# Will this change to a Trainium2 kernel pass its check?

The kernel runs 3 model parts in a row (wan, longf, mobilellm) on the 8 cores of one Trainium2 chip. It is written with Tile and Bass and kept as a source tree under src/, which a build step joins into one file. The check builds it, runs it in the instruction-level simulator with the race detector on, and compares the outputs with a reference. The source before the change passes.

## The change

~~~diff
--- a/src/common/order.py
+++ b/src/common/order.py
@@ -5,10 +5,12 @@
 def chain(*stages):
     for s in stages:
         yield from s
-def first(n, stage):
-    for _ in range(n):
-        next(stage, None)
-        yield
+def play(*steps):
+    for stage, n in steps:
+        if n is None:
+            drain(stage)
+        for _ in range(n or 0):
+            next(stage, None)
 def along(main, *lanes):
     owed = [0.0] * len(lanes)
     for step, _ in enumerate(main):
--- a/src/common/residual.py
+++ b/src/common/residual.py
@@ -1,20 +1,22 @@
 LAG = 3
 def share_and_add(ctx, name, part_buf, recv_buf, chunks, product, finish, ahead, add):
-    net, lines, sent = ctx.net, ctx.net.pair_lines(chunks), []
+    net, lines, sent, late = ctx.net, ctx.net.pair_lines(chunks), [], None
+    def send(c, ps):
+        part, recv = ctx.arena.next(part_buf), ctx.arena.next(recv_buf)
+        finish(c, part, ps)
+        sent.append((recv, net.swap(f"{name}.{c}", recv, part, lines[c])))
+        ahead(c, part)
     def join(c):
         recv, t = sent[c]
         net.land(t, ctx.nc.vector)
         add(c, recv)
         net.retire(f"{name}.{c}", ctx.nc.vector)
-    for c in range(chunks):
-        part, recv = ctx.arena.next(part_buf), ctx.arena.next(recv_buf)
-        finish(c, part, product(c))
-        sent.append((recv, net.swap(f"{name}.{c}", recv, part, lines[c])))
-        ahead(c, part)
-        if c >= LAG:
-            join(c - LAG)
-        yield
-    for c in range(max(0, chunks - LAG), chunks):
-        join(c)
+    for c in range(chunks + 1 + LAG):
+        ps = product(c) if c < chunks else None
+        if late is not None:
+            send(c - 1, late)
+        late = ps
+        if c > LAG:
+            join(c - LAG - 1)
         yield
 
--- a/src/wan/attention.py
+++ b/src/wan/attention.py
@@ -4,7 +4,7 @@
 from src.common.types import F32
 from src.common.vectors import wide
 from src.wan.config import HEADS, T
-S, TR, AV = (4, 6), (3,), (2,)
+S, TR, AV = (4, 6), (3,), (1, 2)
 def attend(ctx, keys, values, mix):
     nc, a, vec = ctx.nc, ctx.arena, ctx.vecs["wan"]
     q, rq, ps, p, pT, st, out = a["qT"], a["rq"], {}, {}, {}, {}, {}
@@ -27,7 +27,10 @@
         if j == 0:
             out[g] = ctx.banks.take(AV, (128, 4, 128), F32)
         accumulate(nc, out[g][:, j, :], [(v[:, 128 * i:128 * i + 128], pT[u][:, b, :]) for b, v in enumerate(values)])
+    def keep(u):
+        t, i = divmod(u, HEADS)
         if i in (3, 5):
-            nc.vector.tensor_add(mix[t][:, 4 * g:4 * g + j + 1, :], out[g][:, 0:j + 1, :], wide(vec.col("b_v", 4 * g, j + 1), 128))
-    yield from pipeline(2 * HEADS, (0, scores), (1, weights), (2, turn), (3, sums))
+            g, n = i // 4, i % 4 + 1
+            nc.vector.tensor_add(mix[t][:, 4 * g:4 * g + n, :], out[g][:, 0:n, :], wide(vec.col("b_v", 4 * g, n), 128))
+    yield from pipeline(2 * HEADS, (0, scores), (1, weights), (2, turn), (3, sums), (4, keep))
 
--- a/src/wan/cross.py
+++ b/src/wan/cross.py
@@ -4,26 +4,35 @@
 from src.common.tables import LN_EXP
 from src.common.types import ACT, ALU, AXIS, F32
 from src.common.vectors import wide
-from src.wan.config import KT
-from src.wan.proj import query_scale, row_sums
+from src.wan.config import HEADS, KT
+from src.wan.proj import query_scale
 S, TR, AV, ACC = (4, 5, 6, 7), (3,), (2,), (0, 1)
 def queries(ctx, t, xb, cq, stat, stat_in):
     nc, a, vec = ctx.nc, ctx.arena, ctx.vecs["wan"]
-    sq = a.next("csq")
-    for g, n in ((0, 4), (1, 2)):
-        ps = ctx.banks.take(ACC, (128, n, 128), F32)
+    sq, ps = a.next("csq"), {}
+    def products(g, n):
+        ps[g] = ctx.banks.take(ACC, (128, n, 128), F32)
         for j in range(n):
             i = 4 * g + j
             w = ctx.stream.get(f"w_cq.{i // 3}", shape=(12, 384))
             at = 128 * (i % 3)
-            accumulate(nc, ps[:, j, :], [(w[:, k, at:at + 128], xb[:, k, :]) for k in range(KT)])
-            if j == 1 and g == 0:
-                yield
+            accumulate(nc, ps[g][:, j, :], [(w[:, k, at:at + 128], xb[:, k, :]) for k in range(KT)])
+    def keep(g, n):
         rows = slice(4 * g, 4 * g + n)
-        nc.vector.tensor_add(cq[:, rows, :], ps[:], wide(vec.col("b_cq", 4 * g, n), 128))
+        nc.vector.tensor_add(cq[:, rows, :], ps[g][:], wide(vec.col("b_cq", 4 * g, n), 128))
         nc.scalar.activation(sq[:, rows, :], cq[:, rows, :], ACT.Square)
-        yield
-    ctx.sums[t] = row_sums(ctx, ACC, f"cq{t}", sq, stat, stat_in, [slice(0, 128)])
+    products(0, 4)
+    yield
+    products(1, 2)
+    keep(0, 4)
+    yield
+    keep(1, 2)
+    yield
+    ps = ctx.banks.take(ACC, (128, 1), F32)
+    accumulate(nc, ps[:], [(sq[:, i, :], ctx.consts.ones[:, 0:1]) for i in range(HEADS)])
+    yield
+    nc.vector.tensor_copy(stat[:], ps[:])
+    ctx.sums[t] = ctx.net.swap(f"cq{t}", stat_in, stat)
     yield
 def attend(ctx, t, cq, stat, stat_in, rc, mix):
     nc, a, vec = ctx.nc, ctx.arena, ctx.vecs["wan"]
@@ -32,9 +41,12 @@
         ps[u], st[u] = ctx.banks.take(S, (128, 2, 256), F32), a.next("st")
         for j in range(2):
             nc.tensor.matmul(ps[u][:, j, :], cq[:, 2 * u + j, :], ck[:, 2 * u + j, :], start=True, stop=True)
+    yield
+    for u in range(3):
         nc.vector.tensor_reduce(st[u][:, 0:2], ps[u][:], axis=AXIS.X, op=ALU.max, negate=True)
     yield
     query_scale(ctx, f"cq{t}", ctx.sums[t], stat, stat_in, rc)
+    yield
     def weights(u):
         p[u] = a.next("p")
         nc.vector.tensor_scalar(st[u][:, 2:4], st[u][:, 0:2], rc[:], None, op0=ALU.mult)
@@ -55,8 +67,9 @@
         for j in range(2):
             i = 2 * u + j
             accumulate(nc, out[g][:, i - 4 * g, :], [(cv[:, b, 128 * i:128 * i + 128], pT[u][:, 2 * j + b, :]) for b in range(2)])
+    def keep(u):
         if u:
-            n = 4 if u == 1 else 2
+            g, n = u // 2, 4 if u == 1 else 2
             nc.vector.tensor_add(mix[:, 4 * g:4 * g + n, :], out[g][:, 0:n, :], wide(vec.col("b_cv", 4 * g, n), 128))
-    yield from pipeline(3, (0, weights), (1, turn), (2, sums))
+    yield from pipeline(3, (0, weights), (1, turn), (2, sums), (2, keep))
 
--- a/src/wan/ffn.py
+++ b/src/wan/ffn.py
@@ -13,8 +13,8 @@
     h = a["h2T"]
     ps = ctx.banks.take((3,), (128, 128), F32)
     column_sums(ctx, ps[:], [xb[:, k, :] for k in range(KT)])
+    yield
     nc.scalar.mul(mean[:], ps[:], 1.0 / D)
-    yield
     for c in range(3):
         rows = slice(4 * c, 4 * c + 4)
         nc.vector.tensor_sub(cen[:, rows, :], res[:, rows, :], mean[:].unsqueeze(1).broadcast_to([128, 4, 128]))
@@ -22,6 +22,7 @@
     yield
     ps = ctx.banks.take((3,), (128, 128), F32)
     column_sums(ctx, ps[:], [sq[:, k, :] for k in range(KT)])
+    yield
     rsqrt(ctx, rstd[:], ps[:], D, EPS)
     yield
     for c in range(3):
@@ -29,7 +30,7 @@
         nc.vector.tensor_mul(cen[:, rows, :], cen[:, rows, :], rstd[:].unsqueeze(1).broadcast_to([128, 4, 128]))
         for k in range(4 * c, 4 * c + 4):
             nc.vector.tensor_scalar(h[:, t, k, :], cen[:, k, :], a["mod_plus"][:, 1, k:k + 1], mod(ctx, 3, k), op0=ALU.mult, op1=ALU.add)
-    yield
+        yield
 def up(ctx, tiles, t=None):
     nc, vec, hid, h = ctx.nc, ctx.vecs["wan"], ctx.arena["hid"], ctx.arena["h2T"]
     for m in tiles:
--- a/src/wan/layer.py
+++ b/src/wan/layer.py
@@ -1,4 +1,4 @@
-from src.common.order import along, chain, drain
+from src.common.order import drain, play
 from src.wan import attention, cross, ffn, ln1, mod, proj, reduce, source, start
 from src.wan.config import HEADS, T
 from src.wan.proj import TURN
@@ -8,8 +8,9 @@
     ctx.stream.ahead(3)
     start.source_vectors(ctx)
     start.vectors(ctx)
+    ctx.stream.ahead(4)
     start.memory_rows(ctx)
-    ctx.stream.ahead(6)
+    ctx.stream.ahead(3)
     start.more_vectors(ctx)
     fetch_more()
     ctx.consts.cast()
@@ -27,8 +28,6 @@
     sent = mod.post(ctx)
     start.products(ctx)
     start.source_products(ctx)
-    drain(start.memory(ctx), source.project(ctx))
-    ctx.source_sent = source.send(ctx)
     start.rotary(ctx)
     ln1.residual(ctx, 1, res[1])
     mod.land(ctx, sent)
@@ -67,6 +66,10 @@
     ctx.q_sums = proj.row_sums(ctx, TURN, "q", sq, a["qstat"], a["qstat_in"], [slice(0, 128), slice(128, 256)])
     ctx.arrivals = [*ctx.net.forward(ctx.k_sent), *ctx.net.forward(ctx.v_sent)]
     yield
+def source_positions(ctx):
+    yield from start.memory(ctx)
+    yield from source.project(ctx)
+    ctx.source_sent = source.send(ctx)
 def before_attention(ctx, res):
     proj.query_scale(ctx, "q", ctx.q_sums, ctx.arena["qstat"], ctx.arena["qstat_in"], ctx.arena["rq"])
     ctx.vecs["wan"].turn(TURN)
@@ -80,30 +83,32 @@
     a, net, nc = ctx.arena, ctx.net, ctx.nc
     ctx.k_in, ctx.v_in, ctx.sums = [a.next("k_in") for _ in range(3)], [a.next("v_in") for _ in range(3)], {}
     res = begin(ctx, fetch_more)
-    k = keys(ctx)
-    for _ in range(HEADS + 2):
-        next(k)
-    drain(along(values(ctx), (k, 0, 1)), queries(ctx))
-    drain(before_attention(ctx, res), prepare)
-    ctx.stream.hold(net, ctx.arrivals[-1])
+    k, v, pieces = keys(ctx), values(ctx), before_attention(ctx, res)
+    play((k, HEADS + 2), (v, 2), (k, None), (v, None), (queries(ctx), None), (source_positions(ctx), None), (pieces, None), (prepare, None))
     for t in ctx.arrivals:
         net.land(t, nc.tensor)
     k_tiles = [a["k_own"], *ctx.k_in]
     v_rows = [v[:, t, :] for v in (a["v_own"], *ctx.v_in) for t in range(2)]
     mix, xb, cq, stat, stat_in, rc = ([a.next(n) for _ in range(2)] for n in ("mixT", "xb", "cqT", "cstat", "cstat_in", "rc"))
+    look = attention.attend(ctx, k_tiles, v_rows, mix)
     out = [reduce.attention_out(ctx, t, "w_o", mix[t], res[t], xb[t], 2, "in_o") for t in range(2)]
     query = [cross.queries(ctx, t, xb[t], cq[t], stat[t], stat_in[t]) for t in range(2)]
-    drain(along(attention.attend(ctx, k_tiles, v_rows, mix), (out[0], 9, 1)))
+    play((look, 10), (out[0], 1), (look, 1), (out[0], 1), (look, 1), (out[0], 1), (look, 1), (out[0], 1), (look, 1),
+         (out[0], 1), (look, 1), (out[0], 1), (look, None), (out[0], 1), (query[0], 1))
     for name in ("k_near", "k_far", "k_hop", "v_near", "v_far", "v_hop"):
         net.retire(name, nc.tensor)
     mix2, xb2 = [a.next("mixT") for _ in range(2)], [a.next("xb") for _ in range(2)]
     seek = [cross.attend(ctx, t, cq[t], stat[t], stat_in[t], rc[t], mix2[t]) for t in range(2)]
     out2 = [reduce.attention_out(ctx, t, "w_co", mix2[t], res[t], xb2[t], None, "in_co") for t in range(2)]
-    drain(query[0], along(seek[0], (chain(reduce.add_bias(ctx, res[0], 2), out[1]), 0, 1)))
-    drain(along(out2[0], (chain(query[1], reduce.add_bias(ctx, res[1], 2)), 2, 1)))
-    drain(along(seek[1], (ffn.norm(ctx, 0, res[0], xb2[0]), 0, 1)))
-    drain(along(out2[1], (ffn.up(ctx, range(0, 9), 0), 2, 1.5)))
-    drain(along(ffn.norm(ctx, 1, res[1], xb2[1]), (reduce.add_bias(ctx, res[0], 1), 0, 1)), ffn.up(ctx, range(0, 9), 1),
-          reduce.add_bias(ctx, res[1], 1), ffn.up(ctx, range(9, 18)))
+    norm = [ffn.norm(ctx, t, res[t], xb2[t]) for t in range(2)]
+    play((query[0], 1), (out[1], 1), (query[0], 2), (out[1], 1), (query[0], 1), (out[1], 1), (seek[0], 1), (out[1], 1), (seek[0], 3),
+         (out[1], 1), (seek[0], 1), (out[1], 1), (seek[0], 1), (out[1], 1), (query[1], 1), (seek[0], 1), (query[1], 2), (seek[0], 1),
+         (reduce.add_bias(ctx, res[0], 2), None), (out2[0], 1), (query[1], 1), (out2[0], 1), (query[1], 1), (out2[0], 1), (seek[1], 1), (out2[0], 1),
+         (seek[1], 3), (out2[0], 1), (seek[1], 1), (out2[0], 1), (seek[1], 1), (out2[0], 1), (norm[0], 1), (seek[1], 1), (norm[0], 1),
+         (seek[1], 1), (reduce.add_bias(ctx, res[1], 2), None), (out2[1], 1), (norm[0], 2), (out2[1], 1), (norm[0], 1), (out2[1], 1), (norm[0], 1), (out2[1], 1),
+         (norm[0], 1))
+    up = [ffn.up(ctx, range(18), t) for t in range(2)]
+    play((up[0], 3), (out2[1], 1), (up[0], 1), (out2[1], 1), (up[0], 1), (out2[1], 1), (norm[1], 1), (up[0], 1), (norm[1], 1),
+         (reduce.add_bias(ctx, res[0], 1), None), (up[0], 1), (norm[1], 1), (up[0], 1), (norm[1], None), (up[0], None), (reduce.add_bias(ctx, res[1], 1), None), (up[1], None))
     drain(ffn.down(ctx, res, half_done))
 
--- a/src/wan/plan.py
+++ b/src/wan/plan.py
@@ -10,23 +10,23 @@
         Buf("b_vrows", (16, 128), BF16, s, s), Buf("b_vcols", (128, 16), F32, s, s),
         Buf("e_vrows", (24, 128), BF16, s, "w_mod"), Buf("e_vcols", (128, 24), F32, s, "w_q"),
         Buf("w_vrows", (96, 128), BF16, s, "w_mem"), Buf("w_vcols", (128, 96), F32, s, "w_down"),
-        Buf("s_vrows", (8, 128), BF16, s, "w_mod"), Buf("s_vcols", (128, 8), F32, s, "w_mod"),
-        Buf("bg", (128, 12), F32, s, "w_q"), Buf("gg", (128, 2), F32, s, "w_mod"), Buf("bg_source", (128, 2), F32, s, "w_mod"),
+        Buf("s_vrows", (8, 128), BF16, s, "w_mod"), Buf("s_vcols", (128, 8), F32, s, "w_mem"),
+        Buf("bg", (128, 12), F32, s, "w_q"), Buf("gg", (128, 2), F32, s, "w_mem"), Buf("bg_source", (128, 2), F32, s, "w_mem"),
         Buf("mod_own", (128, 9), F32, s, "w_mod"), Buf("mod_rows", (9, 128), F32, s, "w_mod"),
         Buf("mods_rows", (72, 128), F32, s, "w_mod"), Buf("mods", (128, 72), F32, s, "w_down"),
         Buf("mod_plus", (128, 2, KT), F32, s, "w_up"), Buf("mod_bias", (128, 3, KT), F32, s, "w_down"),
         Buf("x_rows", (128, 2, 1536), BF16, s, "w_mod"), Buf("n_rows", (128, 2, 1536), BF16, s, "w_mod"),
         Buf("bn", (128, 2, 3, 6), F32, s, s), Buf("mv", (128, 2, 2), F32, s, s),
         Buf("nT", (128, 2, KT, 128), BF16, s, "w_mod"),
-        Buf("mem_rows", (128, 2, 1536), BF16, s, "w_mod"), Buf("memT", (128, KT, MEM), BF16, s, "w_mod"),
-        Buf("ck_part", (128, 2, MEM), BF16, s, "w_q"), Buf("cv_part", (128, 2, 192), BF16, s, "w_q"),
-        Buf("ck_sq", (128, 2, MEM), BF16, s, "w_mod"), Buf("ck_sum", (1, MEM), F32, s, "w_q"), Buf("ck_sums", (8, MEM), F32, s, "w_mem"),
+        Buf("mem_rows", (128, 2, 1536), BF16, s, "w_mem"), Buf("memT", (128, KT, MEM), BF16, "w_q", "w_mem"),
+        Buf("ck_part", (128, 2, MEM), BF16, "w_mem", "w_mem"), Buf("cv_part", (128, 2, 192), BF16, "w_mem", "w_mem"),
+        Buf("ck_sq", (128, 2, MEM), BF16, "w_mem", "w_mem"), Buf("ck_sum", (1, MEM), F32, "w_mem", "w_mem"), Buf("ck_sums", (8, MEM), F32, s, "w_mem"),
         Buf("xres", (128, KT, 128), F32, s, "w_down", copies=2),
         Buf("hT", (128, 2, KT, 128), BF16, "w_mod", "w_q"),
         Buf("cs_rows", (128, 2, 2, 64), BF16, s, "w_mod"), Buf("cs_twice", (128, 2, 2, 128), BF16, s, "w_mod"),
         Buf("cosT", (128, T), F32, s, "w_q"), Buf("sinT", (128, T), F32, s, "w_q"),
-        Buf("xg", (128, 2, T), BF16, "w_kv", "w_mem", copies=3), Buf("sq", (128, 6, T), BF16, "w_kv", "w_mem", copies=2),
-        Buf("t1", (128, 2, T), F32, "w_kv", "w_mem", copies=2), Buf("t3", (128, 2, T), F32, "w_kv", "w_mem", copies=3),
+        Buf("xg", (128, 2, T), BF16, "w_kv", "w_q", copies=2), Buf("sq", (128, 6, T), BF16, "w_kv", "w_q"),
+        Buf("t1", (128, 2, T), F32, "w_kv", "w_q", copies=2), Buf("t3", (128, 2, T), F32, "w_kv", "w_kv", copies=3),
         Buf("kstat", (128, T), F32, "w_kv", "w_q"), Buf("kstat_in", (128, T), F32, s, "w_kv"),
         Buf("rk", (128, T), F32, "w_kv", "w_mem", copies=2),
         Buf("qstat", (128, 2), F32, s, "w_down"), Buf("qstat_in", (128, 2), F32, s, "w_down"), Buf("rq", (128, 2), F32, s, "w_down"),
@@ -60,11 +60,11 @@
         out.append(Load(f"{w}.{c}", ((0, 128, (12, n)), None, tall(ins["wan_" + w], slice(384 * c, 384 * c + n)))))
     for c in range(3):
         tall12("w_mod", c)
-    out.append(Load("w_ckv", ((0, 128, (12, 192)), None, tall(ins["wan_w_ck"], slice(0, 192))),
-                    ((12 * 192, 128, (12, 192)), None, tall(ins["wan_w_cv"], slice(0, 192)))))
     for w in ("w_k", "w_v", "w_q"):
         for c in range(2):
             tall12(w, c)
+    out.append(Load("w_ckv", ((0, 128, (12, 192)), None, tall(ins["wan_w_ck"], slice(0, 192))),
+                    ((12 * 192, 128, (12, 192)), None, tall(ins["wan_w_cv"], slice(0, 192)))))
     for w in ("w_o", "w_cq", "w_co"):
         for c in range(2):
             if w == "w_cq":
~~~

## Review

The diff moves work between generators, drops copies of sq and xg, ends t1 at an earlier stage, and moves w_ckv behind w_q in the load list. This listing asks which files src/ holds, so that the arena and bank code can be found.

~~~text
$ wc -l src/*
    1 src/NAME
  206 src/build.py
   60 src/common/arena.py
   39 src/common/consts.py
   15 src/common/context.py
   99 src/common/exchange.py
    5 src/common/fetch.py
   16 src/common/layernorm.py
    6 src/common/matmul.py
   19 src/common/norms.py
   29 src/common/order.py
    7 src/common/rank0.py
   19 src/common/residual.py
   27 src/common/softmax.py
   43 src/common/stream.py
    9 src/common/tables.py
    9 src/common/transpose.py
    6 src/common/types.py
   28 src/common/vectors.py
   35 src/longf/attention.py
   10 src/longf/config.py
   21 src/longf/handover.py
   19 src/longf/layer.py
   19 src/longf/output.py
   36 src/longf/plan.py
   30 src/longf/qkv.py
    7 src/longf/specs.py
   24 src/longf/start.py
   49 src/longf/sublayer.py
   11 src/main.py
   35 src/mobilellm/attention.py
   10 src/mobilellm/config.py
   37 src/mobilellm/handover.py
   36 src/mobilellm/layer.py
   44 src/mobilellm/plan.py
   39 src/mobilellm/qkv.py
    6 src/mobilellm/specs.py
   24 src/mobilellm/start.py
   70 src/mobilellm/sublayer.py
   50 src/schedule.py
   32 src/wan/attention.py
   11 src/wan/config.py
   61 src/wan/cross.py
   78 src/wan/ffn.py
  108 src/wan/layer.py
   24 src/wan/ln1.py
   50 src/wan/mod.py
   19 src/wan/output.py
   81 src/wan/plan.py
   67 src/wan/proj.py
   33 src/wan/reduce.py
   52 src/wan/source.py
   12 src/wan/specs.py
   48 src/wan/start.py
 1931 total
~~~

The listing gave the files, with src/common/arena.py at 60 lines. This read asks how the arena places buffers with start and end phases, and how banks are taken and freed.

~~~text
$ cat -n src/common/arena.py | sed -n '1,60p'
1	from dataclasses import dataclass
2	from concourse import bass, mybir
3	BANK = 2048
4	LIMIT = 212_800
5	@dataclass(frozen=True)
6	class Buf:
7	    name: str
8	    shape: tuple
9	    dtype: object
10	    first: str
11	    last: str
12	    copies: int = 1
13	    @property
14	    def slot_bytes(self):
15	        n = 1
16	        for d in self.shape[1:]:
17	            n *= d
18	        return -(-n * mybir.dt.size(self.dtype) // 32) * 32
19	    @property
20	    def bytes(self):
21	        return self.slot_bytes * self.copies
22	def place(bufs, stages):
23	    at = {s: i for i, s in enumerate(stages)}
24	    span = {b.name: (at[b.first], at[b.last]) for b in bufs}
25	    placed = {}
26	    for b in sorted(bufs, key=lambda b: -b.bytes * (1 + span[b.name][1] - span[b.name][0])):
27	        lo, hi = span[b.name]
28	        assert lo <= hi, b.name
29	        taken = sorted((placed[o.name], placed[o.name] + o.bytes) for o in bufs
30	                       if o.name in placed and span[o.name][0] <= hi and lo <= span[o.name][1])
31	        off = 0
32	        for a, z in taken:
33	            if off + b.bytes <= a:
34	                break
35	            off = max(off, z)
36	        assert off + b.bytes <= LIMIT, f"SBUF plan: no room for {b.name}"
37	        placed[b.name] = off
38	    return placed
39	class Arena:
40	    def __init__(self, pool, bufs, stages):
41	        self.pool, self.bufs = pool, {b.name: b for b in bufs}
42	        assert len(self.bufs) == len(bufs), "two buffers of one name"
43	        self.offsets, self.made, self.turn = place(bufs, stages), {}, {}
44	    def __getitem__(self, name):
45	        if name not in self.made:
46	            self.made[name] = self.next(name)
47	        return self.made[name]
48	    def next(self, name):
49	        b = self.bufs[name]
50	        turn = self.turn[name] = self.turn.get(name, -1) + 1
51	        off = self.offsets[name] + b.slot_bytes * (turn % b.copies)
52	        return self.pool.tile(list(b.shape), b.dtype, name=f"{name}_{turn}", offset=off)
53	class Banks:
54	    def __init__(self, pool):
55	        self.pool, self.turn, self.count = pool, {}, 0
56	    def take(self, ring, shape, dtype):
57	        turn = self.turn[ring] = self.turn.get(ring, -1) + 1
58	        self.count += 1
59	        bank = ring[turn % len(ring)]
60	        return self.pool.tile(list(shape), dtype, name=f"ps{self.count}", offset=bank * BANK)
~~~

src/common/arena.py lines 22-52 place buffers by lifetime in named stages, and indexing the arena by a name creates its tile at the first use, while next creates one at each call. A new hazard is a psum tile held one step longer by share_and_add. Which banks do products and adds take in src/wan/reduce.py?

~~~text
$ cat -n src/wan/reduce.py | sed -n '1,33p'
1	from src.common.matmul import accumulate
2	from src.common.residual import share_and_add
3	from src.common.types import F32
4	from src.common.vectors import wide
5	from src.wan.mod import mod
6	ACC = (0, 1)
7	def attention_out(ctx, t, weight, mix, res, xb, scale, recv):
8	    nc, xa = ctx.nc, {}
9	    def product(c):
10	        ps = ctx.banks.take(ACC, (128, 4, 128), F32)
11	        for j in range(4):
12	            m = 4 * c + j
13	            w, at = ctx.stream.get(f"{weight}.{m // 6}", shape=(6, 768)), 128 * (m % 6)
14	            accumulate(nc, ps[:, j, :], [(w[:, i, at:at + 128], mix[:, i, :]) for i in range(6)])
15	        return ps
16	    def finish(c, part, ps):
17	        if scale is None:
18	            nc.scalar.copy(part[:], ps[:])
19	        else:
20	            nc.vector.tensor_mul(part[:], ps[:], wide(mod(ctx, scale, 4 * c, 4), 128))
21	    def ahead(c, part):
22	        xa[c] = ctx.arena.next("xa")
23	        nc.gpsimd.tensor_add(xa[c][:], res[:, 4 * c:4 * c + 4, :], part[:])
24	    def add(c, got):
25	        nc.vector.tensor_add(xb[:, 4 * c:4 * c + 4, :], xa[c][:], got[:])
26	        nc.gpsimd.tensor_add(res[:, 4 * c:4 * c + 4, :], xa[c][:], got[:])
27	    yield from share_and_add(ctx, f"{weight}{t}", "part", recv, 3, product, finish, ahead, add)
28	def add_bias(ctx, res, row):
29	    nc, bias = ctx.nc, ctx.arena["mod_bias"]
30	    for c in range(3):
31	        rows = res[:, 4 * c:4 * c + 4, :]
32	        nc.gpsimd.tensor_add(rows, rows, wide(bias[:, row, 4 * c:4 * c + 4], 128))
33	    yield
~~~

This read asks how pipeline and along in src/common/order.py count their steps, since the new play lists fixed counts.

~~~text
$ cat -n src/common/order.py | sed -n '1,29p'
1	def drain(*stages):
2	    for s in stages:
3	        for _ in s:
4	            pass
5	def chain(*stages):
6	    for s in stages:
7	        yield from s
8	def first(n, stage):
9	    for _ in range(n):
10	        next(stage, None)
11	        yield
12	def along(main, *lanes):
13	    owed = [0.0] * len(lanes)
14	    for step, _ in enumerate(main):
15	        for n, (stage, first, rate) in enumerate(lanes):
16	            if step >= first:
17	                owed[n] += rate
18	            while owed[n] >= 1.0:
19	                owed[n] -= 1.0
20	                next(stage, None)
21	        yield
22	    for stage, _, _ in lanes:
23	        yield from stage
24	def pipeline(n, *steps):
25	    for i in range(n + max(skew for skew, _ in steps)):
26	        for skew, work in steps:
27	            if 0 <= i - skew < n:
28	                work(i - skew)
29	        yield
~~~

By order.py lines 24-29 and the diff, out[0]'s product takes ACC (0, 1) after ten steps of attention, while attention now accumulates in AV (1, 2); bank 1 may be shared. Which tile does attention hold at each step?

~~~text
$ cat -n src/wan/attention.py | sed -n '1,32p'
1	from src.common.matmul import accumulate
2	from src.common.order import pipeline
3	from src.common.softmax import divide, exponents, flip
4	from src.common.types import F32
5	from src.common.vectors import wide
6	from src.wan.config import HEADS, T
7	S, TR, AV = (4, 6), (3,), (2,)
8	def attend(ctx, keys, values, mix):
9	    nc, a, vec = ctx.nc, ctx.arena, ctx.vecs["wan"]
10	    q, rq, ps, p, pT, st, out = a["qT"], a["rq"], {}, {}, {}, {}, {}
11	    def scores(u):
12	        t, i = divmod(u, HEADS)
13	        ps[u] = ctx.banks.take(S, (128, 1024), F32)
14	        for b, k in enumerate(keys):
15	            nc.tensor.matmul(ps[u][:, T * b:T * b + T], q[:, i, 128 * t:128 * t + 128], k[:, i, :], start=True, stop=True)
16	    def weights(u):
17	        t = u // HEADS
18	        p[u], st[u] = a.next("p"), a.next("st")
19	        exponents(ctx, ps[u][:], p[u][:], st[u], rq[:, t:t + 1])
20	    def turn(u):
21	        divide(ctx, p[u][:], st[u])
22	        pT[u] = a.next("pT")
23	        flip(ctx, TR, p[u][:], [(128 * b, 128) for b in range(8)], pT[u][:], nc.vector.tensor_copy if u % 3 == 2 else nc.scalar.copy)
24	    def sums(u):
25	        t, i = divmod(u, HEADS)
26	        g, j = divmod(i, 4)
27	        if j == 0:
28	            out[g] = ctx.banks.take(AV, (128, 4, 128), F32)
29	        accumulate(nc, out[g][:, j, :], [(v[:, 128 * i:128 * i + 128], pT[u][:, b, :]) for b, v in enumerate(values)])
30	        if i in (3, 5):
31	            nc.vector.tensor_add(mix[t][:, 4 * g:4 * g + j + 1, :], out[g][:, 0:j + 1, :], wide(vec.col("b_v", 4 * g, j + 1), 128))
32	    yield from pipeline(2 * HEADS, (0, scores), (1, weights), (2, turn), (3, sums))
~~~

Lines 24-31 of src/wan/attention.py hold out[g] from the head with j = 0 to head 3 or 5, so the second token tile's out[0] spans steps where out[0] products run. Which rings start with 0 or 1 in all of src/?

~~~text
$ grep -rnE '\(0, 1\)|\(1, 2\)|\(0, 1, 2|\(1,\)' src
src/wan/proj.py:5:ACC, TURN = (0, 1, 2, 3), (4, 5, 6, 7)
src/wan/reduce.py:6:ACC = (0, 1)
src/wan/cross.py:9:S, TR, AV, ACC = (4, 5, 6, 7), (3,), (2,), (0, 1)
src/wan/cross.py:13:    for g, n in ((0, 4), (1, 2)):
src/wan/source.py:6:ACC = (0, 1, 2, 3)
src/wan/mod.py:27:    ps = ctx.banks.take((1,), (9, 128), F32)
src/wan/mod.py:37:    ps = ctx.banks.take((1,), (128, 72), F32)
src/wan/ffn.py:9:ACC = (0, 1, 2, 3, 4, 5, 6, 7)
src/mobilellm/handover.py:15:    ps = ctx.banks.take((0, 1), (128, T), F32)
src/mobilellm/layer.py:6:RING = (0, 1, 2, 3, 4, 5, 6, 7)
src/mobilellm/sublayer.py:8:RING = (0, 1, 2, 3)
src/mobilellm/sublayer.py:50:            ps = ctx.banks.take((0, 1, 2, 3, 4, 5, 6, 7), (128, 4, T), F32)
src/mobilellm/attention.py:6:S, TR, AV = (4, 5, 6, 7), (2, 3), (0, 1)
src/longf/layer.py:3:RING = (0, 1, 2, 3, 4, 5, 6, 7)
src/longf/sublayer.py:9:RING = (0, 1, 2, 3)
src/longf/sublayer.py:29:    centered(ctx, (0, 1), z, zb, a.next("l_mean"), a.next("l_rstd"), z, zb, D, EPS, 3)
src/longf/sublayer.py:42:        ps = ctx.banks.take((0, 1, 2, 3, 4, 5, 6, 7), (128, T), F32)
src/longf/attention.py:6:S, TR, AV = (4, 5, 6, 7), (2, 3), (0, 1)
~~~

Rings (0, 1) and (1, 2) have no taker in src/wan/ ahead of attention, so product 1 takes bank 1 while out[0] of the second token tile, also bank 1, still has heads to add. No (1, 2) ring besides AV appears, so AV's third take is bank 1. This read asks in which order src/schedule.py runs the layers.

~~~text
$ cat -n src/schedule.py | sed -n '1,50p'
1	from src.common import consts
2	from src.common.arena import Arena, Banks
3	from src.common.context import Ctx
4	from src.common.exchange import Net
5	from src.common.order import chain, drain
6	from src.common.rank0 import store
7	from src.common.stream import Stream, ring_buf
8	from src.common.tables import Tables
9	from src.common.types import BF16
10	from src.longf import handover as longf_handover
11	from src.longf import layer as longf
12	from src.longf import output as longf_output
13	from src.longf import plan as longf_plan
14	from src.longf import start as longf_start
15	from src.mobilellm import handover as mobilellm_handover
16	from src.mobilellm import layer as mobilellm
17	from src.mobilellm import plan as mobilellm_plan
18	from src.mobilellm import start as mobilellm_start
19	from src.wan import layer as wan
20	from src.wan import output as wan_output
21	from src.wan import plan as wan_plan
22	def run(tc, ins, outs, sbuf, psum):
23	    nc = tc.nc
24	    stages = wan_plan.STAGES + longf_plan.STAGES + mobilellm_plan.STAGES
25	    arena = Arena(sbuf, [ring_buf(stages), *consts.bufs(stages), *wan_plan.bufs(), *longf_plan.bufs(stages[0]), *mobilellm_plan.bufs(stages[0])], stages)
26	    ctx = Ctx(nc, tc, ins, outs, arena, Banks(psum))
27	    ctx.net, ctx.rank, ctx.tables = Net(tc), nc.partition_id(), Tables(nc)
28	    ctx.stream = Stream(tc, arena, wan_plan.loads(ins) + longf_plan.loads(ins) + mobilellm_plan.loads(ins))
29	    holds = [nc.dram_tensor(f"y{i}_hold", shape, BF16) for i, shape in enumerate(([1024, 1536], [640, 768]))]
30	    with tc.manual_schedule():
31	        ctx.consts = consts.Consts(ctx)
32	        handed = []
33	        wan.run(ctx, lambda: (longf_start.fetches(ctx), mobilellm_start.fetches(ctx)),
34	                chain(longf.prepare(ctx), mobilellm.prepare(ctx)), lambda: handed.append(longf_handover.send(ctx)))
35	        drain(wan_output.rows(ctx))
36	        y0 = wan_output.send(ctx, holds[0])
37	        longf.run(ctx, handed[0])
38	        longf_output.rows(ctx)
39	        h = mobilellm_handover.columns(ctx)
40	        mobilellm_handover.rows(ctx)
41	        y1 = longf_output.send(ctx, holds[1])
42	        def stores():
43	            ctx.stream.ahead(99)
44	            for i, t in enumerate((y0, y1)):
45	                ctx.net.land(t, nc.sync)
46	                store(ctx, outs[i][:, :], holds[i][:, :])
47	        mobilellm.run(ctx, h, stores)
48	        mobilellm.store_rows(ctx)
49	    for name in list(ctx.net.open):
50	        ctx.net.retire(name, nc.sync)
~~~

src/schedule.py line 30 runs the layers under manual_schedule. This grep asks what the docs state on tiles placed at one offset, on their release, and on use after release.

~~~text
$ grep -rnE 'offset=|overlap|released|manual_schedule|deadlock|stale' docs
(library or docs, not printed)
~~~

docs/SKILL.md line 167 and docs/trainium-docs/programming-models/02-tile.md line 29 point to a section on tile offsets. This grep asks where that section and the release rules lie in 02-tile.md.

~~~text
$ grep -rnE 'offset|release|manual' docs/trainium-docs/programming-models/02-tile.md
(library or docs, not printed)
~~~

Lines 29-60 and 184 of 02-tile.md, as printed by the search, say the first write of a tile placed with offset= waits for the last use of tiles written earlier on its bytes, and inside a manual region each listed engine, or every engine if none is listed, issues in written order. Does accumulate in src/common/matmul.py run on the tensor engine?

~~~text
$ cat -n src/common/matmul.py | sed -n '1,6p'
1	def accumulate(nc, out, pairs):
2	    pairs = list(pairs)
3	    for i, (lhsT, rhs) in enumerate(pairs):
4	        nc.tensor.matmul(out, lhsT, rhs, start=i == 0, stop=i == len(pairs) - 1)
5	def parts(out, n):
6	    return out.rearrange("p (a b) -> p a b", a=n)
~~~

accumulate in src/common/matmul.py issues on nc.tensor (line 4). This read asks what the manual schedule section states on an engine whose written order makes it wait on itself.

~~~text
$ cat -n docs/trainium-docs/programming-models/02-tile.md | sed -n '182,210p'
(library or docs, not printed)
~~~

02-tile.md says of a manual region that the compile stops as a deadlock where an instruction needs a pool slot and nothing but a later instruction on its own engine would free it. This grep asks for the sizes of the constants and of HEADS, T, KT and the FF counts.

~~~text
$ grep -rnE '^ *[A-Z_, ]+ = |Buf\(\"(c_|ones|id|exact|turn)|Buf\(' src/wan/config.py
1:NAME = "wan"
2:D, T, MEM = 1536, 256, 256
3:KT = D // 128
4:HEADS, HD = 6, 128
5:OWN = HEADS * HD
6:FF, FF_OWN = 4480, 2240
7:UP_TILES = 18
8:EPS = 1e-6
9:SCALE = 0.088388348
10:KEYS = 1024
11:CHUNK = 3
~~~

HEADS is 6. The SBUF fit stays open. Does the check stop on bank 1?

## Verdict

1. The change sets attention's AV from (2,) to (1, 2) and plays out[0] after ten attention steps; src/wan/reduce.py line 6 keeps ACC = (0, 1). Before, AV touched bank 2 alone, so the two could interleave.
2. The grep over src/ shows no other ring (1, 2). Banks.take counts turns per ring, so the takes at u = 0, 4, 6 get banks 1, 2, 1.
3. With HEADS = 6, sums(6) at step 9 opens the second token tile's out[0] in bank 1. sums(7), (8), (9) follow at steps 10 to 12; keep(9) reads it at step 13.
4. out[0] takes products 0, 1, 2 after steps 9, 10, 11. Ring (0, 1) alternates, so product 0 or 1 takes bank 1 at either parity, before sums(8) and sums(9).
5. Tile makes that product's first write wait for the older tile's last use, keep(9). keep(9) needs sums(9), which stands behind the product on nc.tensor, fixed by manual_schedule (src/schedule.py line 30). This is a cycle.
6. Step counts of out[0] (7), query (5) and seek (8) match the play lists, closing lost work there.
7. Open: SBUF room for the longer mem_rows, and ring reuse after hold's removal. Bank 1 weighs most: deadlock.

Forecast: deadlock.

## The check

~~~text
tile_stack_wan_longf_mobilellm.py: 52 modules, 1804 lines
E   concourse.bass_interp.DeadlockException: Deadlock detected!
E   Tile ps81_8434 (needed by I-8435, InstMatmult from src/common/matmul.py:4) is waiting for a slot of tag 'offset=2048 bytes=2048 bufs=1 align_bytes=32' of pool 'banks' (bufs=1); all of that tag's slots are held by ps77_8363.
E   If the tiles on a line above must be live at the same time, raise bufs= for their tag or give some of them another tag.
E   If tiles on the same bytes must be live at the same time, give one of them other bytes, for example with offset= or a larger ring window.
Core 0 deadlocked waiting for tile slot ps81_8434 (space=PSUM, bytes=262144, tag=Some("offset=2048 bytes=2048 bufs=1 align_bytes=32_banks_98")) in I-8435
(cores stuck: [0]; every core's waits and its program are in check.log)
1 failed
~~~

## Finding the cause

The check does stop on bank 1: ps81 at offset 2048 waits for ps77 on the same bytes, a deadlock found at the build. Both tiles are identified by the take order from step 9 on. Does swapping the two banks of AV let every out tile end before a product needs its bank?

ps81 waits for offset 2048, which is bank 1, held by ps77. The change set AV in src/wan/attention.py line 7 to (1, 2). Its third take, by sums(6) at step 9, is bank 1 and ps77. Then product 0 takes ps78, scores(10) ps79, turn(8) likely ps80, and product 1 of out[0], after step 10, takes ps81 from ACC (0, 1), also bank 1. ps77 is still to be written by sums(8) and sums(9) and read by keep(9) at step 13. Those matmuls stand behind ps81's matmuls on the tensor engine in the manual schedule, so neither can finish. With (2, 1) the second tile's first group takes bank 2; bank 1 is read last by keep(5) at step 9, then taken by sums(10) at step 13, after send(1) has read product 1.

~~~diff
--- a/src/wan/attention.py
+++ b/src/wan/attention.py
@@ -4,7 +4,7 @@
 from src.common.types import F32
 from src.common.vectors import wide
 from src.wan.config import HEADS, T
-S, TR, AV = (4, 6), (3,), (1, 2)
+S, TR, AV = (4, 6), (3,), (2, 1)
 def attend(ctx, keys, values, mix):
     nc, a, vec = ctx.nc, ctx.arena, ctx.vecs["wan"]
     q, rq, ps, p, pT, st, out = a["qT"], a["rq"], {}, {}, {}, {}, {}
~~~

The build should get past the bank 1 cycle, since bank 1 is idle for attention from step 10 to step 12, while out[0] uses it. The whole check likely passes with attention still on two banks; the SBUF plan did not stop the first build.

~~~text
tile_stack_wan_longf_mobilellm.py: 52 modules, 1804 lines
Relative error of output 0 in the simulator: 2.441e-03
Relative error of output 1 in the simulator: 4.992e-03
Relative error of output 2 in the simulator: 5.871e-03
1 passed
~~~

## Why

The change set AV in src/wan/attention.py to (1, 2), while out[0] in src/wan/reduce.py kept ACC (0, 1). sums(6) at step 9 then opened the second token tile's first group in bank 1, as ps77, and product 1 of out[0], written after step 10, took bank 1 as ps81. ps81 waited for ps77, whose remaining matmuls, sums(8) and sums(9), came later in the tensor engine's written order; Tile's scheduler reported the deadlock at the build. Swapping AV to (2, 1), the one edit, made the check pass, which bears this out. In the build that failed, a product of out[0] took a bank between the first and last matmul of an attention group there; in the source before the change and the version that passed, none did.

Read before the verdict: src/common/arena.py:1-60, src/wan/reduce.py:1-33, src/common/order.py:1-29, src/wan/attention.py:1-32, src/schedule.py:1-50, src/common/matmul.py:1-6, docs/trainium-docs/programming-models/02-tile.md:182-210.
